# Will this change to a Trainium2 kernel pass its check?

The kernel runs 3 model parts in a row (ast, sdxl, stablelm) on the 8 cores of one Trainium2 chip. It is written with Tile and Bass and kept as a source tree under src/, which a build step joins into one file. The check builds it, runs it in the instruction-level simulator with the race detector on, and compares the outputs with a reference. The source before the change passes.

## The change

~~~diff
--- a/src/ast/layer.py
+++ b/src/ast/layer.py
@@ -16,7 +16,7 @@
         x = p.x_in if i == 0 else p.x
         qkv(k, p, i, x, pieces, warm)
         p.ones = zero_row(k, p.Q)
-        attend(k, p, HEADS, window=(22, 31)[i], filler=constants if i == 1 else None)
+        attend(k, p, HEADS, window=(22, 31)[i], before=constants if i == 1 else None)
         if i == 1:
             sdxl.load_wide(k, ("b_o",))
         pieces = out(k, p, i)
--- a/src/common/attend.py
+++ b/src/common/attend.py
@@ -1,7 +1,7 @@
 from src.common.dims import ACTF, ALU, AXIS, BF16, HEAD, P, SCALE, UNIT
 from src.common.heads import mix_plan
 V_COLS = HEAD + 2
-def attend(k, p, heads, window, filler=None, gelu_next=True):
+def attend(k, p, heads, window, before=None, after=None):
     ex, nc = k.exchange, k.nc
     att = Attention(k, heads, p)
     k.stream.window(window, p.got["v"])
@@ -11,14 +11,16 @@
         ex.send("mix", mix_plan(heads, u, p.mixT, p.mix_in))
     ready_qk = [p.got["k"], p.got["q"], (k.pool, p.ones), (k.act, k.act.at)]
     ex.sent("mix").wait(nc.scalar, ex.sent("mix").at)
-    if filler:
-        filler()
-    k.warm(3 if filler else 10, k.arena.banks[7])
+    if before:
+        before()
+    k.warm(3 if before else 10, k.arena.banks[7])
     att.run(ready_qk, [p.got["v"]], after_unit)
     p.got["mix"] = ex.got("mix", 8 * heads.slots)
-    if gelu_next:
+    if after:
+        after()
+    else:
         nc.scalar.preload_act_table(ACTF.Gelu_apprx_tanh)
-    k.warm(8, k.arena.banks[5])
+        k.warm(8, k.arena.banks[5])
 class Attention:
     def __init__(self, k, heads, p):
         self.k, self.h = k, heads
--- a/src/sdxl/cross_attention.py
+++ b/src/sdxl/cross_attention.py
@@ -10,10 +10,8 @@
     nc, cols = k.nc, p.cols
     sources = [(p.x[:, a:z], tally, mark) for a, z, tally, mark in pieces]
     g, b = (lambda c: cols.get("g_c", c)), (lambda c: cols.get("b_c", c))
-    filler = lambda: memory.keys_values(k, p)
-    ready = layer_norm(k, p.x, sources, EPS, CHUNKS, g, b, k.arena.banks[6:8], on_act=3, filler=filler)
-    memory.send(k, p)
-    for tally, mark in ready:
+    filler = lambda: k.warm(10, k.arena.banks[5])
+    for tally, mark in layer_norm(k, p.x, sources, EPS, CHUNKS, g, b, k.arena.banks[6:8], on_act=3, filler=filler):
         tally.wait(nc.tensor, mark)
     for half, bank in enumerate(k.arena.banks[0:2]):
         w = k.stream.use(f"sdxl_cq{half}")
@@ -109,7 +107,6 @@
     k.pool.wait(nc.tensor, k.pool.at)
     queries(k, p, pieces)
     tally, mark = p.got["memory"]
-    k.stream.window(39, (tally, mark))
     tally.wait(nc.tensor, mark)
     spread = memory.spread_values(k, p)
     k.exchange.sent("mix").wait(nc.vector, k.exchange.sent("mix").at)
--- a/src/sdxl/layer.py
+++ b/src/sdxl/layer.py
@@ -11,7 +11,7 @@
     qkv(k, p, y0, pieces)
     p.ones = zero_row(k, p.Q)
     gather()
-    attend(k, p, HEADS, window=66, gelu_next=False)
+    attend(k, p, HEADS, window=58, before=lambda: memory.keys(k, p), after=lambda: memory.values(k, p))
     p.load_wide(k, ("b_co", "b_down"))
     memory.clear_q2(k, p)
     return out(k, p, y0)
--- a/src/sdxl/memory.py
+++ b/src/sdxl/memory.py
@@ -29,11 +29,8 @@
         k.act.tick(nc.scalar.copy(dst, out.rearrange("p (c m) -> p c m", c=8)))
         bank.give(k.act)
     p.memT_mark = k.act.at
-def keys_values(k, p):
+def keys(k, p):
     turn(k, p)
-    keys(k, p)
-    values(k, p)
-def keys(k, p):
     nc, bank = k.nc, k.arena.banks[4]
     w = k.stream.use("sdxl_ck")
     k.act.wait(nc.tensor, p.memT_mark)
@@ -60,9 +57,7 @@
     k.pe.wait(nc.scalar, m)
     k.act.tick(nc.scalar.copy(p.v_own[:], bank.ap[:, :OWN_KV]))
     bank.give(k.act)
-    p.v_own_mark = k.act.at
-def send(k, p):
-    k.act.wait(k.nc.gpsimd, p.v_own_mark)
+    k.act.wait(nc.gpsimd, k.act.at)
     k.exchange.send("memory", lambda me, to: key_moves(p, me) + value_moves(p, me))
     p.got["memory"] = k.exchange.got("memory", 8)
 def cuts(start, count, *steps):
--- a/src/sdxl/self_attention.py
+++ b/src/sdxl/self_attention.py
@@ -17,7 +17,7 @@
     )
     pieces = pieces + [(0, WIDTH - WRAP, *pieces[-1][2:])]
     share(k, p, norm, y0, pieces, lambda: k.warm(10, k.arena.banks[5]), buffer=p.h_pair, blocks=WRAP // 128)
-    k.stream.window(13, p.got["pair_a"])
+    k.stream.window(23, p.got["pair_a"])
     k.warm(9, k.arena.banks[5])
     for tally, mark in [*p.h_ready, p.got["pair_a"]]:
         tally.wait(k.nc.tensor, mark)
@@ -30,7 +30,7 @@
     k.dve.tick(nc.vector.tensor_tensor(p.xb[:, :WRAP], y0[:, :], bias[:, :WRAP], op=ALU.add))
     m = k.dve.tick(nc.vector.tensor_tensor(p.xb[:, WRAP:], y0[:, : WIDTH - WRAP], bias[:, WRAP:], op=ALU.add))
     tally, mark = p.got["mix"]
-    k.stream.window(26, (tally, mark))
+    k.stream.window(65, (tally, mark), p.got["memory"])
     tally.wait(nc.tensor, mark)
     ex.sent("y0").wait(nc.vector, ex.sent("y0").at)
     return project(k, p, "sdxl_o", p.mix_in, CHUNKS, PIECES, k.arena.banks[0:4], m)
~~~

## Review

The diff moves the memory key and value work from cross attention into the sdxl self attention and changes stream windows. This listing is to find out which files src/ holds.

~~~text
$ wc -l src/*
     1 src/NAME
    36 src/ast/attention.py
     8 src/ast/config.py
    28 src/ast/layer.py
    60 src/ast/mlp.py
    69 src/ast/plan.py
   206 src/build.py
   112 src/common/arena.py
   155 src/common/attend.py
    14 src/common/chip.py
    62 src/common/consts.py
    47 src/common/core.py
    15 src/common/dims.py
    78 src/common/exchange.py
    71 src/common/heads.py
    85 src/common/mlp.py
    74 src/common/norm.py
    11 src/common/proj.py
    75 src/common/qkv.py
    20 src/common/residual.py
    26 src/common/section.py
   103 src/common/stream.py
    26 src/common/tally.py
    26 src/main.py
    71 src/schedule.py
    10 src/sdxl/config.py
   144 src/sdxl/cross_attention.py
    23 src/sdxl/layer.py
    85 src/sdxl/memory.py
    87 src/sdxl/mlp.py
    70 src/sdxl/plan.py
    36 src/sdxl/self_attention.py
    99 src/stablelm/attention.py
    16 src/stablelm/config.py
    73 src/stablelm/heads.py
    35 src/stablelm/inputs.py
    33 src/stablelm/layer.py
    28 src/stablelm/output.py
   101 src/stablelm/plan.py
    33 src/stablelm/weights.py
  2352 total
~~~

The listing showed src/sdxl/memory.py at 85 lines, and the diff moves the calls of its functions. This read is to find out which banks, tallies and buffers keys, values and send use.

~~~text
$ cat -n src/sdxl/memory.py | sed -n '1,80p'
1	from src.common.dims import BF16, HEAD, P
2	from src.sdxl.config import CHUNKS, MEM, MEM_CHUNKS, OWN_KV
3	def constants(k, p):
4	    nc = k.nc
5	    def pool(emit):
6	        k.pool.wait(nc.gpsimd, k.pool.at)
7	        k.pool.tick(emit())
8	    pool(lambda: nc.gpsimd.memset(p.Vc[:, :, HEAD], 1.0))
9	    pool(lambda: nc.gpsimd.memset(p.nmcT[:], 0.0))
10	    pool(lambda: nc.gpsimd.tensor_copy(p.onehot[:], k.ident[:, 0:4].unsqueeze(2).to_broadcast([P, 4, P])))
11	def clear_q2(k, p):
12	    nc = k.nc
13	    k.pe.wait(nc.gpsimd, k.pe.at)
14	    for side, rows in ((0, slice(HEAD, P)), (1, slice(0, HEAD))):
15	        k.pool.wait(nc.gpsimd, k.pool.at)
16	        k.pool.tick(nc.gpsimd.memset(p.q2[rows, :, side, :], 0.0))
17	def turn(k, p):
18	    nc, banks = k.nc, k.arena.banks
19	    k.loaded("mem", nc.tensor)
20	    for h in range(2):
21	        bank = banks[4 + h]
22	        bank.claim(nc.tensor)
23	        out = bank.ap.bitcast(BF16)
24	        for j in range(8):
25	            c = 8 * h + j
26	            ins = nc.tensor.transpose(out[:, j * P : (j + 1) * P], p.mem[:, c * P : (c + 1) * P], k.ident[:])
27	        k.pe.wait(nc.scalar, k.pe.tick(ins))
28	        dst = p.memT[:, 8 * h : 8 * h + 8, :]
29	        k.act.tick(nc.scalar.copy(dst, out.rearrange("p (c m) -> p c m", c=8)))
30	        bank.give(k.act)
31	    p.memT_mark = k.act.at
32	def keys_values(k, p):
33	    turn(k, p)
34	    keys(k, p)
35	    values(k, p)
36	def keys(k, p):
37	    nc, bank = k.nc, k.arena.banks[4]
38	    w = k.stream.use("sdxl_ck")
39	    k.act.wait(nc.tensor, p.memT_mark)
40	    bank.claim(nc.tensor)
41	    for rows, col in ((P, 0), (OWN_KV - P, P)):
42	        for c in range(MEM_CHUNKS):
43	            ins = nc.tensor.matmul(
44	                bank.ap[:rows, col : col + MEM], lhsT=w[:, c, col : col + rows], rhs=p.memT[:, c, :], start=c == 0, stop=c == MEM_CHUNKS - 1
45	            )
46	    m = k.pe.tick(ins)
47	    k.stream.release("sdxl_ck", m)
48	    k.pe.wait(nc.scalar, m)
49	    k.act.tick(nc.scalar.copy(p.k_own[:, 0, :], bank.ap[:, :MEM]))
50	    k.act.tick(nc.scalar.copy(p.k_own[: OWN_KV - P, 1, :], bank.ap[: OWN_KV - P, MEM : 2 * MEM]))
51	    bank.give(k.act)
52	def values(k, p):
53	    nc, bank = k.nc, k.arena.banks[5]
54	    w = k.stream.use("sdxl_cv")
55	    bank.claim(nc.tensor)
56	    for c in range(MEM_CHUNKS):
57	        ins = nc.tensor.matmul(bank.ap[:, :OWN_KV], lhsT=p.memT[:, c, :], rhs=w[:, c, :], start=c == 0, stop=c == MEM_CHUNKS - 1)
58	    m = k.pe.tick(ins)
59	    k.stream.release("sdxl_cv", m)
60	    k.pe.wait(nc.scalar, m)
61	    k.act.tick(nc.scalar.copy(p.v_own[:], bank.ap[:, :OWN_KV]))
62	    bank.give(k.act)
63	    p.v_own_mark = k.act.at
64	def send(k, p):
65	    k.act.wait(k.nc.gpsimd, p.v_own_mark)
66	    k.exchange.send("memory", lambda me, to: key_moves(p, me) + value_moves(p, me))
67	    p.got["memory"] = k.exchange.got("memory", 8)
68	def cuts(start, count, *steps):
69	    edges = {0, count}
70	    for origin, step in steps:
71	        edges |= {e for e in range(1, count) if (start + e - origin) % step == 0}
72	    edges = sorted(edges)
73	    return [(a, b - a) for a, b in zip(edges, edges[1:])]
74	def key_moves(p, me):
75	    out, first = [], OWN_KV * me
76	    for s, n in cuts(first, OWN_KV, (0, P), (first, P)):
77	        g = first + s
78	        out.append((p.k_own[s % P : s % P + n, s // P, :], p.KTc[g % P : g % P + n, g // P, :]))
79	    return out
80	def value_moves(p, me):
~~~

The file listing gave src/common/stream.py 103 lines, and the change alters several window calls. This read is to find out how a window orders weight loads and what bounds the number in it.

~~~text
$ cat -n src/common/stream.py | sed -n '1,80p'
1	from src.common.arena import RING
2	from src.common.chip import ARMS, rank_of
3	from src.common.dims import HEAD, P
4	from src.common.tally import Tally
5	STEP = 3200
6	AHEAD = 4
7	class Entry:
8	    def __init__(self, name, src, chunks, cols):
9	        self.name, self.src, self.chunks, self.cols = name, src, chunks, cols
10	        self.bytes = 2 * chunks * cols
11	        self.offset = self.ap = None
12	        self.marks = []
13	        self.freed = None
14	class HalfEntry(Entry):
15	    def __init__(self, name, w, chunks, heads):
16	        self.w, self.widths = w, [n * HEAD for _, n in heads.runs[0]]
17	        self.firsts = [[first * HEAD for first, _ in half] for half in heads.runs]
18	        super().__init__(name, None, chunks, sum(self.widths))
19	class Side:
20	    def __init__(self, name, emit, size):
21	        self.name, self.emit, self.bytes = name, emit, size
22	class Stream:
23	    def __init__(self, k):
24	        self.k, self.nc, self.eng = k, k.nc, k.nc.sync
25	        self.sems = [Tally(k.tc, f"load{i}") for i in range(2 * AHEAD)]
26	        self.queue, self.resident, self.by_name, self.late = [], [], {}, []
27	        self.head = 0
28	        self.steps = []
29	    def add(self, items):
30	        self.queue += items
31	        for e in items:
32	            assert e.name not in self.by_name, e.name
33	            self.by_name[e.name] = e
34	    def use(self, name, eng=None):
35	        e = self.by_name[name]
36	        while e.ap is None:
37	            self.late.append(self.queue[0].name)
38	            assert self._next(), f"{name}: the ring is too small for this order"
39	        for tally, mark in e.marks:
40	            tally.wait(eng or self.nc.tensor, mark)
41	        return e.ap
42	    def release(self, name, mark=None):
43	        self.by_name[name].freed = self.k.pe.at if mark is None else mark
44	    def window(self, kilobytes, *after):
45	        left = 1024 * kilobytes
46	        while self.queue and self.queue[0].bytes <= left:
47	            size = self.queue[0].bytes
48	            for tally, mark in after:
49	                tally.wait(self.eng, mark)
50	            if not self._next():
51	                return
52	            left -= size
53	    def _next(self):
54	        e = self.queue[0]
55	        if isinstance(e, Side):
56	            self.queue.pop(0)
57	            e.emit()
58	            return True
59	        at = self.head if self.head + e.bytes <= RING else 0
60	        over = [r for r in self.resident if r.offset < at + e.bytes and r.offset + r.bytes > at]
61	        if any(r.freed is None for r in over):
62	            return False
63	        self.queue.pop(0)
64	        for r in over:
65	            self.k.pe.wait(self.eng, r.freed)
66	        self.resident = [r for r in self.resident if r not in over] + [e]
67	        e.offset = at
68	        flat = self.k.arena.ring[:, at // 2 : at // 2 + e.bytes // 2]
69	        e.ap = flat.rearrange("p (c m) -> p c m", c=e.chunks)
70	        step = max(1, STEP // (2 * e.cols))
71	        for c in range(0, e.chunks, step):
72	            part = slice(c, min(c + step, e.chunks))
73	            if isinstance(e, HalfEntry):
74	                self._step(lambda rank: self._half(e, part, rank % 2), by_rank=True, loads=2)
75	            else:
76	                self._step(lambda rank: [(e.ap[:, part], e.src[:, part])])
77	        e.marks = self.steps[-AHEAD:]
78	        self.head = at + e.bytes
79	        return True
80	    def _half(self, e, part, half):
~~~

The stream takes RING from src/common/arena.py. This read is to find out how the arena holds the ring and the placed tiles.

~~~text
$ cat -n src/common/arena.py | sed -n '1,80p'
1	from src.common.dims import BANK, BF16, F32, P
2	from src.common.tally import Slot
3	RING = 91 * 1024
4	KEPT = RING
5	KEPT_PLAN = dict(
6	    ident=(0, 256),
7	    cols=(256, 1024),
8	    wide=(1280, 9216),
9	    x=(10496, 5120),
10	    xb=(15616, 5120),
11	    xn=(20736, 2560),
12	    hT=(23296, 1920),
13	    mix_in=(25216, 1920),
14	    stats=(27136, 192),
15	    small=(27328, 64),
16	    nm2=(27392, 64),
17	    nmb=(27456, 64),
18	    recs=(27520, 64),
19	    onehot=(27584, 1024),
20	    nmc=(28608, 64),
21	    nmcT=(28672, 1152),
22	    kvc=(29824, 832),
23	    lm_tables=(30656, 512),
24	    lm_cos=(31168, 672),
25	    lm_sin=(31840, 672),
26	    lm_masks=(32512, 512),
27	    idle=(33024, 1024),
28	    lm_shift=(34048, 32),
29	    lm_bias=(34080, 32),
30	)
31	KEPT_BYTES = 34112
32	SHARED = KEPT + KEPT_BYTES
33	SHARED_PLAN = dict(
34	    qT=(0, 1920),
35	    kT=(1920, 1920),
36	    v=(3840, 2560),
37	    Q=(6400, 3840),
38	    K=(10240, 4608),
39	    V=(14848, 3840),
40	    PT0=(18688, 4608),
41	    PT1=(23296, 4608),
42	    mixT=(27904, 2304),
43	    mixn0=(30208, 384),
44	    mixn1=(30592, 384),
45	    scratch=(30976, 2304),
46	    KTc=(33280, 2560),
47	    Vs=(18688, 2560),
48	    Vc=(35840, 3840),
49	    sdxl_hT=(57600, 3840),
50	    mem=(62208, 4096),
51	    memT=(49920, 4096),
52	    q2=(21760, 3840),
53	    PTc=(39680, 3840),
54	    mix_tok=(27904, 2560),
55	    hT_all=(49920, 7680),
56	    sdxl_part=(21760, 7680),
57	    ast_hT=(39680, 2304),
58	    ast_hid=(41984, 4608),
59	    ast_part=(46592, 1536),
60	    ast_sums=(48128, 1536),
61	    sums_in=(39680, 10240),
62	    hid=(57600, 7680),
63	    act0=(65280, 768),
64	    act1=(66048, 768),
65	    lm_hT=(0, 7680),
66	    lm_xres=(12288, 1536),
67	    lm_mix_all=(13824, 10240),
68	    lm_q=(24064, 1344),
69	    lm_k=(25408, 1344),
70	    lm_t0=(26752, 1344),
71	    lm_t1=(28096, 1344),
72	    lm_spun0=(29440, 1344),
73	    lm_spun1=(30784, 1344),
74	    lm_Q=(32128, 2688),
75	    lm_K=(34816, 2688),
76	    lm_PT0=(37504, 1920),
77	    lm_PT1=(39424, 1920),
78	    lm_V=(41344, 1600),
79	    lm_mix=(42944, 1536),
80	    lm_mixT=(44480, 1280),
~~~

The diff puts keys and values around the attention run inside the common attend function. This read is to find out which banks, semaphores and engines that run uses and where the mix exchange is set up.

~~~text
$ cat -n src/common/attend.py | sed -n '1,80p'
1	from src.common.dims import ACTF, ALU, AXIS, BF16, HEAD, P, SCALE, UNIT
2	from src.common.heads import mix_plan
3	V_COLS = HEAD + 2
4	def attend(k, p, heads, window, filler=None, gelu_next=True):
5	    ex, nc = k.exchange, k.nc
6	    att = Attention(k, heads, p)
7	    k.stream.window(window, p.got["v"])
8	    def after_unit(u):
9	        ex.drain("k", "q", "v")
10	        k.act.wait(nc.gpsimd, k.act.at)
11	        ex.send("mix", mix_plan(heads, u, p.mixT, p.mix_in))
12	    ready_qk = [p.got["k"], p.got["q"], (k.pool, p.ones), (k.act, k.act.at)]
13	    ex.sent("mix").wait(nc.scalar, ex.sent("mix").at)
14	    if filler:
15	        filler()
16	    k.warm(3 if filler else 10, k.arena.banks[7])
17	    att.run(ready_qk, [p.got["v"]], after_unit)
18	    p.got["mix"] = ex.got("mix", 8 * heads.slots)
19	    if gelu_next:
20	        nc.scalar.preload_act_table(ACTF.Gelu_apprx_tanh)
21	    k.warm(8, k.arena.banks[5])
22	class Attention:
23	    def __init__(self, k, heads, p):
24	        self.k, self.h = k, heads
25	        self.Q, self.K, self.V, self.mixT, self.PT, self.mixn = p.Q, p.K, p.V, p.mixT, p.PT, p.mixn
26	        b = k.arena.banks
27	        self.s_banks, self.t_banks, self.a_bank, self.r_bank = b[0:2], [b[2:4], b[4:6]], b[6], b[7]
28	        self.nm2, self.nmb, self.recs = p.maxima
29	        self.row_marks, self.t_marks, self.norm_marks = {}, {}, {}
30	    def run(self, ready_qk, ready_v, after_unit):
31	        nc = self.k.nc
32	        self.ready_v, self.after_unit = ready_v, after_unit
33	        for tally, mark in ready_qk:
34	            tally.wait(nc.tensor, mark)
35	        last = len(self.h.units) - 1
36	        steps = [(u, tb, half) for u in range(last + 1) for tb in range(3) for half in range(2)]
37	        def scores(n, warm=0):
38	            for s in steps[:n]:
39	                self.score(*s)
40	                self.k.warm(warm, self.a_bank, P)
41	            del steps[:n]
42	        scores(6, warm=1)
43	        self.row(0)
44	        scores(2)
45	        lag = None
46	        for u in range(last + 1):
47	            for j in range(3):
48	                self.probs(u, j)
49	                scores(1 if (u, j) > (0, 0) else 2)
50	                if lag is not None:
51	                    self.values(*lag)
52	                lag = (u, j)
53	                if j == 1 and u < last:
54	                    self.row(u + 1)
55	                if j == 2 and u > 0:
56	                    self.turn(u - 1)
57	                scores(1)
58	        self.values(*lag)
59	        self.turn(last)
60	    def score(self, u, tb, half):
61	        k, nc = self.k, self.k.nc
62	        slot, q0, _ = self.h.units[u]
63	        bank = self.s_banks[half]
64	        bank.claim(nc.tensor)
65	        q = self.Q[:, q0 + tb * P : q0 + (tb + 1) * P]
66	        m = k.pe.tick(nc.tensor.matmul(bank.ap[:, :UNIT], lhsT=q, rhs=self.K[:, slot, half * UNIT : (half + 1) * UNIT], start=True, stop=True))
67	        k.pe.wait(nc.vector, m)
68	        k.dve.tick(nc.vector.tensor_reduce(self.nm2[:, u % 2, tb, half : half + 1], bank.ap[:, :UNIT], axis=AXIS.X, op=ALU.max, negate=True))
69	        bank.give(k.dve)
70	        if (tb, half) == (2, 1):
71	            k.dve.wait(nc.vector, k.dve.at)
72	            if u >= 2:
73	                k.pe.wait(nc.vector, self.row_marks[u - 2][0])
74	            nm = self.nm2[:, u % 2]
75	            k.dve.tick(nc.vector.tensor_tensor(self.nmb[:, u % 2, 0:3], nm[:, :, 0], nm[:, :, 1], op=ALU.min))
76	            self.row_marks[u] = [None, k.dve.at]
77	    def row(self, u):
78	        k, nc = self.k, self.k.nc
79	        _, q0, _ = self.h.units[u]
80	        k.dve.wait(nc.tensor, self.row_marks[u][1])
~~~

The memory send goes through k.exchange, and the change moves it before out. This read is to find out how send, sent, got and drain count and order their increments.

~~~text
$ cat -n src/common/exchange.py | sed -n '1,78p'
1	from concourse import bass
2	from src.common.chip import ARMS, ENGINES, FAR, NEAR, place_of, rank_of
3	from src.common.dims import CORES
4	from src.common.tally import Tally
5	PORTS = 32
6	class Exchange:
7	    def __init__(self, k):
8	        self.k, self.nc = k, k.nc
9	        self.arrivals, self.departures = {}, {}
10	    def arrived(self, name):
11	        if name not in self.arrivals:
12	            self.arrivals[name] = Tally(self.k.tc, f"arrived_{name}")
13	        return self.arrivals[name]
14	    def sent(self, name):
15	        if name not in self.departures:
16	            self.departures[name] = Tally(self.k.tc, f"sent_{name}")
17	        return self.departures[name]
18	    def send(self, name, plan, distances=range(CORES), ends=None):
19	        ends = ends or (lambda d: name)
20	        for d in distances:
21	            self.arrived(ends(d))
22	        counts, idle = set(), []
23	        for arm in self.nc.gpsimd.switch_core_id(n=ARMS):
24	            me = rank_of(arm)
25	            transfers = []
26	            for mask, group in ((NEAR, range(0, 4)), (FAR, range(4, 8))):
27	                pieces = []
28	                for d in distances:
29	                    if d not in group:
30	                        continue
31	                    moves = plan(me, me ^ d)
32	                    end = dict(write_sem=self.arrived(ends(d)).sem, **place_of(arm, me ^ d))
33	                    moves = [m for src, dst in moves for m in cut(src, dst)]
34	                    if mask == FAR:
35	                        moves = moves[len(moves) // 2 :] + moves[: len(moves) // 2]
36	                    pieces += [([src], [bass.Dst(dst, **end)]) for src, dst in moves]
37	                if pieces:
38	                    transfers.append(bass.RemoteDMATransfer(dma_engine_mask=mask, pieces=pieces))
39	            if transfers:
40	                self.nc.gpsimd.remote_dma_fused(transfers, local_sem=self.sent(name).sem)
41	                counts.add(ENGINES * len(transfers))
42	            else:
43	                idle.append(rank_of(arm))
44	        assert len(counts) == 1, (name, counts)
45	        if idle:
46	            for arm in self.nc.gpsimd.switch_core_id(n=ARMS):
47	                if rank_of(arm) in idle:
48	                    self.nc.gpsimd.sem_inc(self.sent(name).sem, max(counts))
49	        self.sent(name).expect(counts.pop())
50	    def spread(self, name, src, slot):
51	        self.send(name, lambda me, to: [(src, slot(me))], distances=(2, 4, 6, 1), ends=lambda d: f"{name}{d}")
52	        for arm in self.nc.vector.switch_core_id(n=ARMS):
53	            self.nc.vector.tensor_copy(slot(rank_of(arm)), src).then_inc(self.k.dve.sem, 1)
54	        self.k.dve.expect(1)
55	        marks = [(self.k.dve, self.k.dve.at), self.got(f"{name}1", 1)]
56	        for d in (2, 4, 6):
57	            tally, mark = self.got(f"{name}{d}", 1)
58	            marks.append((tally, mark))
59	            tally.wait(self.nc.gpsimd, mark)
60	            self.send(f"{name}_on", lambda me, to, d=d: [(slot(me ^ d), slot(me ^ d))], distances=(1,))
61	        return marks + [self.got(f"{name}_on", 3)]
62	    def reached(self, eng, marks, halfway):
63	        tally, mark = marks[2]
64	        tally.wait(eng, mark)
65	        halfway()
66	        for tally, mark in marks:
67	            tally.wait(eng, mark)
68	    def got(self, name, senders):
69	        return self.arrived(name), self.arrived(name).expect(ENGINES * senders)
70	    def drain(self, *names):
71	        for name, tally in self.departures.items():
72	            if not names or name in names:
73	                tally.wait(self.nc.gpsimd, tally.at)
74	def cut(src, dst):
75	    side = dst if "SB" in str(dst.space) else src
76	    first, n = side.start_partition(), side.shape[0]
77	    edges = [0] + [e for e in range(1, n) if (first + e) % PORTS == 0] + [n]
78	    return [(src[a:z], dst[a:z]) for a, z in zip(edges, edges[1:])]
~~~

The arena puts Vs and PT0 both at 18688 of SHARED, and send is ordered by local tallies and exchange marks. This read is to find out which units write and read PT0 and when the last read happens.

~~~text
$ cat -n src/common/attend.py | sed -n '80,155p'
80	        k.dve.wait(nc.tensor, self.row_marks[u][1])
81	        self.r_bank.claim(nc.tensor)
82	        out = self.r_bank.ap[HEAD : HEAD + 1]
83	        for tb in range(3):
84	            ins = nc.tensor.matmul(out[:, tb * P : (tb + 1) * P], lhsT=self.nmb[:, u % 2, tb : tb + 1], rhs=k.ident[:], start=True, stop=True)
85	        m = self.row_marks[u][0] = k.pe.tick(ins)
86	        k.pe.wait(nc.scalar, m)
87	        self.row_marks[u][1] = k.act.tick(nc.scalar.copy(self.Q[HEAD : HEAD + 1, q0 : q0 + UNIT], out[:, :UNIT]))
88	        self.r_bank.give(k.act)
89	    def probs(self, u, j):
90	        k, nc = self.k, self.k.nc
91	        slot, q0, _ = self.h.units[u]
92	        if j == 0:
93	            k.act.wait(nc.tensor, self.row_marks[u][1])
94	        pair = self.t_banks[(3 * u + j) % 2]
95	        for i, bank in enumerate(pair):
96	            bank.claim(nc.tensor)
97	            keys = self.K[:, slot, (2 * j + i) * P : (2 * j + i + 1) * P]
98	            ins = nc.tensor.matmul(bank.ap[:, :UNIT], lhsT=keys, rhs=self.Q[:, q0 : q0 + UNIT], start=True, stop=True)
99	        k.pe.wait(nc.scalar, k.pe.tick(ins))
100	        first = 2 + 2 * ((3 * u + j) % 2)
101	        src = k.arena.psum[:, first : first + 2, :UNIT]
102	        pt = self.PT[u % 2]
103	        if j == 0:
104	            pt.claim(nc.scalar)
105	        self.t_marks[u, j] = k.act.tick(nc.scalar.activation(pt.ap[:, 2 * j : 2 * j + 2, :], src, ACTF.Exp, scale=SCALE))
106	        for bank in pair:
107	            bank.give(k.act)
108	    def values(self, u, j):
109	        k, nc = self.k, self.k.nc
110	        slot, _, _ = self.h.units[u]
111	        if (u, j) == (0, 0):
112	            for tally, mark in self.ready_v:
113	                tally.wait(nc.tensor, mark)
114	        if j == 0:
115	            self.a_bank.claim(nc.tensor)
116	        k.act.wait(nc.tensor, self.t_marks[u, j])
117	        pt, n = self.PT[u % 2], HEAD + 1
118	        for c in (2 * j, 2 * j + 1):
119	            v = self.V[:, c, V_COLS * slot : V_COLS * slot + n]
120	            for tb in range(3):
121	                ins = nc.tensor.matmul(
122	                    self.a_bank.ap[:, tb * n : (tb + 1) * n],
123	                    lhsT=pt.ap[:, c, tb * P : (tb + 1) * P],
124	                    rhs=v,
125	                    start=(c, tb) == (0, 0),
126	                    stop=c == 5,
127	                    skip_group_check=True,
128	                )
129	        if j < 2:
130	            return
131	        k.pe.wait(nc.vector, k.pe.tick(ins))
132	        pt.give(k.pe)
133	        sums = self.a_bank.ap[:, : 3 * n].rearrange("t (b n) -> t b n", b=3)
134	        rec = self.recs[:, u % 2, 0:3]
135	        k.dve.wait(nc.vector, k.dve.tick(nc.vector.reciprocal(rec, sums[:, :, HEAD])))
136	        mixn = self.mixn[u % 2]
137	        mixn.claim(nc.vector)
138	        k.dve.tick(nc.vector.tensor_tensor(mixn.ap, sums[:, :, :HEAD], rec.unsqueeze(2).to_broadcast([P, 3, HEAD]), op=ALU.mult))
139	        self.a_bank.give(k.dve)
140	        self.norm_marks[u] = k.dve.at
141	    def turn(self, u):
142	        k, nc = self.k, self.k.nc
143	        slot, q0, _ = self.h.units[u]
144	        rows = self.h.mix_rows(slot)
145	        k.dve.wait(nc.tensor, self.norm_marks[u])
146	        self.r_bank.claim(nc.tensor)
147	        out, mixn = self.r_bank.ap.bitcast(BF16)[rows], self.mixn[u % 2]
148	        for tb in range(3):
149	            ins = nc.tensor.transpose(out[:, tb * P : (tb + 1) * P], mixn.ap[:, tb, :], k.ident[:])
150	        k.pe.wait(nc.scalar, k.pe.tick(ins))
151	        mixn.give(k.pe)
152	        at = self.h.mix_col(slot) + (q0 - 2 * slot * UNIT)
153	        k.act.tick(nc.scalar.copy(self.mixT[rows, at : at + UNIT], out[:, :UNIT]))
154	        self.r_bank.give(k.act)
155	        self.after_unit(u)
~~~

The diff changes two windows in the sdxl self attention. This read is to find out the waits in the pair exchange and in out.

~~~text
$ cat -n src/sdxl/self_attention.py | sed -n '1,36p'
1	from src.common.dims import ALU
2	from src.common.mlp import Norm, share
3	from src.common.qkv import Split, kqv
4	from src.common.residual import project
5	from src.sdxl.config import CHUNKS, EPS, HEADS, PIECES, WIDTH
6	WRAP = 768
7	def qkv(k, p, y0, pieces):
8	    cols = p.cols
9	    norm = Norm(
10	        CHUNKS,
11	        EPS,
12	        lambda c: cols.get("g_a", c),
13	        lambda c: cols.get("b_a", c),
14	        on_act=3,
15	        groups=(((0, 1), "pair_a"),),
16	        targets=lambda b: [b, b + 6] if b < 4 else [b],
17	    )
18	    pieces = pieces + [(0, WIDTH - WRAP, *pieces[-1][2:])]
19	    share(k, p, norm, y0, pieces, lambda: k.warm(10, k.arena.banks[5]), buffer=p.h_pair, blocks=WRAP // 128)
20	    k.stream.window(13, p.got["pair_a"])
21	    k.warm(9, k.arena.banks[5])
22	    for tally, mark in [*p.h_ready, p.got["pair_a"]]:
23	        tally.wait(k.nc.tensor, mark)
24	    kqv(k, p, Split("sdxl", HEADS, CHUNKS, blocks=(2, 2, 1), pieces=((0, 320), (320, 320))))
25	def out(k, p, y0):
26	    nc, ex = k.nc, k.exchange
27	    bias = p.wide_of("b_o")
28	    k.loaded("sdxl_b_o", nc.vector)
29	    k.dve.wait(nc.vector, p.x_mark)
30	    k.dve.tick(nc.vector.tensor_tensor(p.xb[:, :WRAP], y0[:, :], bias[:, :WRAP], op=ALU.add))
31	    m = k.dve.tick(nc.vector.tensor_tensor(p.xb[:, WRAP:], y0[:, : WIDTH - WRAP], bias[:, WRAP:], op=ALU.add))
32	    tally, mark = p.got["mix"]
33	    k.stream.window(26, (tally, mark))
34	    tally.wait(nc.tensor, mark)
35	    ex.sent("y0").wait(nc.vector, ex.sent("y0").at)
36	    return project(k, p, "sdxl_o", p.mix_in, CHUNKS, PIECES, k.arena.banks[0:4], m)
~~~

Open hazards are Vs over PT0, early KTc writes, ring order and bank reuse. This read is to find out how many attention units one core runs.

~~~text
$ cat -n src/common/heads.py | sed -n '1,71p'
1	from src.common.dims import CORES, HALF, HEAD, OWN, P, TOKENS, UNIT
2	class Heads:
3	    def __init__(self, full, runs):
4	        self.full, self.slots, self.runs = full, full + 1, runs
5	        self.halves = [[h for first, n in half for h in range(first, first + n)] for half in runs]
6	        for rank in range(CORES):
7	            assert {self.half(self.head(rank, s)) for s in range(self.slots)} == {0, 1}
8	        self.units = [(f, 2 * f * UNIT + h * UNIT, range(4 * h, 4 * h + 4)) for f in range(full) for h in (0, 1)]
9	        self.units.append((full, 2 * full * UNIT, range(CORES)))
10	    def head(self, rank, slot):
11	        return CORES * slot + rank if slot < self.full else CORES * slot + rank // 2
12	    def half(self, head):
13	        return 0 if head in self.halves[0] else 1
14	    def made_by(self, me, to):
15	        mine = self.halves[me % 2]
16	        return [(s, mine.index(self.head(to, s))) for s in range(self.slots) if self.head(to, s) in mine]
17	    def queries(self, rank, slot):
18	        return (0, OWN) if slot < self.full else (rank % 2 * HALF, HALF)
19	    def mix_col(self, slot):
20	        return TOKENS if slot == 2 else 0
21	    def mix_rows(self, slot):
22	        return slice(HEAD, P) if slot == 1 else slice(0, HEAD)
23	def rows_of(head):
24	    return slice(head % 2 * HEAD, head % 2 * HEAD + HEAD)
25	def token_runs(rank, first=0, count=OWN, at=None):
26	    start = OWN * rank + first if at is None else at
27	    out, done = [], 0
28	    while done < count:
29	        chunk, p = divmod(start + done, P)
30	        n = min(count - done, P - p)
31	        out.append((first + done, n, chunk, p))
32	        done += n
33	    return out
34	def k_plan(h, kT, K):
35	    def plan(me, to):
36	        out = []
37	        for s, i in h.made_by(me, to):
38	            for group, rank in enumerate((me, me ^ 1)):
39	                src = kT[rows_of(i), i // 2, group * OWN : (group + 1) * OWN]
40	                out.append((src, K[0:HEAD, s, OWN * rank : OWN * (rank + 1)]))
41	        return out
42	    return plan
43	def q_plan(h, qT, Q):
44	    def plan(me, to):
45	        out = []
46	        for s, i in h.made_by(me, to):
47	            first, n = h.queries(to, s)
48	            for group, rank in enumerate((me, me ^ 1)):
49	                at, col = group * OWN + first, 2 * s * UNIT + n * rank
50	                out.append((qT[rows_of(i), i // 2, at : at + n], Q[0:HEAD, col : col + n]))
51	        return out
52	    return plan
53	def v_plan(h, v, V):
54	    def plan(me, to):
55	        out = []
56	        for s, i in h.made_by(me, to):
57	            col = (HEAD + 2) * s
58	            for group, rank in enumerate((me, me ^ 1)):
59	                for row, n, chunk, p in token_runs(rank):
60	                    out.append((v[row : row + n, group, i * HEAD : (i + 1) * HEAD], V[p : p + n, chunk, col : col + HEAD]))
61	        return out
62	    return plan
63	def mix_plan(h, unit, mixT, mix_in):
64	    slot, _, ranks = h.units[unit]
65	    def plan(me, to):
66	        if to not in ranks:
67	            return []
68	        head, (first, n) = h.head(me, slot), h.queries(me, slot)
69	        at = h.mix_col(slot) + n * to
70	        return [(mixT[h.mix_rows(slot), at : at + n], mix_in[rows_of(head), head // 2, first : first + n])]
71	    return plan
~~~

The sdxl self attention takes HEADS and CHUNKS, and memory.py takes MEM and OWN_KV, from the sdxl config, whose values those lines did not show. This read is to find out these numbers for the ring sizes and for the unit count.

~~~text
$ cat -n src/sdxl/config.py | sed -n '1,10p'
1	from src.common.heads import Heads
2	WIDTH = 1280
3	CHUNKS = 10
4	OWN_BLOCKS = 10
5	MEM = 128
6	MEM_CHUNKS = 16
7	OWN_KV = 160
8	EPS = 1e-5
9	HEADS = Heads(full=2, runs=(((0, 8), (16, 2)), ((8, 8), (18, 2))))
10	PIECES = tuple((str(i // 2), 320 * (i % 2), 320 * i, 320) for i in range(4))
~~~

The self attention lines call kqv after the window that the change sets to 23. This read is to find out where k, q and v are released in the ring, what kqv waits for, and what the k, q and v arrivals can order across cores.

~~~text
$ cat -n src/common/qkv.py | sed -n '1,75p'
1	from src.common.dims import ALU, OWN, P
2	from src.common.heads import k_plan, q_plan, v_plan
3	PAIR = 2 * OWN
4	class Split:
5	    def __init__(self, layer, heads, chunks, blocks, pieces, bias=None, v_bias=None):
6	        self.layer, self.heads, self.chunks, self.blocks, self.pieces = layer, heads, chunks, blocks, pieces
7	        self.bias, self.v_bias = bias, v_bias
8	def kqv(k, p, s):
9	    nc, banks = k.nc, k.arena.banks
10	    at = 0
11	    for name, out in (("k", p.kT), ("q", p.qT)):
12	        channel_blocks(k, p, s, name, out, [banks[(at + n) % 6] for n in range(len(s.blocks))])
13	        at += len(s.blocks)
14	        plan = k_plan(s.heads, p.kT, p.K) if name == "k" else q_plan(s.heads, p.qT, p.Q)
15	        k.exchange.send(name, plan)
16	        p.got[name] = k.exchange.got(name, 8)
17	    w = k.stream.use(f"{s.layer}_v")
18	    n = 0
19	    for group in range(2):
20	        for first, cols in s.pieces:
21	            bank = banks[(6 + n) % 8]
22	            bank.claim(nc.tensor)
23	            for c in range(s.chunks):
24	                ins = nc.tensor.matmul(
25	                    bank.ap[:OWN, :cols], lhsT=p.h_pair[:, group, c, :], rhs=w[:, c, first : first + cols], start=c == 0, stop=c == s.chunks - 1
26	                )
27	            m = k.pe.tick(ins)
28	            act = s.v_bias is None and n % 2 == 1
29	            eng, tally = (nc.scalar, k.act) if act else (nc.vector, k.dve)
30	            k.pe.wait(eng, m)
31	            if n < 2:
32	                k.exchange.sent("v").wait(eng, k.exchange.sent("v").at)
33	            dst, src = p.v[:, group, first : first + cols], bank.ap[:OWN, :cols]
34	            if act:
35	                k.act.tick(nc.scalar.copy(dst, src))
36	            elif s.v_bias is None:
37	                k.dve.tick(nc.vector.tensor_copy(dst, src))
38	            else:
39	                k.dve.tick(nc.vector.tensor_tensor(dst, src, s.v_bias(first, cols), op=ALU.add))
40	            bank.give(tally)
41	            n += 1
42	    k.stream.release(f"{s.layer}_v")
43	    p.h_pair_read = (k.pe, k.pe.at)
44	    k.dve.wait(nc.gpsimd, k.dve.at)
45	    k.act.wait(nc.gpsimd, k.act.at)
46	    k.exchange.send("v", v_plan(s.heads, p.v, p.V))
47	    p.got["v"] = k.exchange.got("v", 8)
48	def channel_blocks(k, p, s, name, out, banks):
49	    nc, first = k.nc, 0
50	    w = k.stream.use(f"{s.layer}_{name}")
51	    for n, bank in zip(s.blocks, banks):
52	        bank.claim(nc.tensor)
53	        for j in range(n):
54	            col = (first + j) * P
55	            dst = bank.ap[:, j * PAIR : (j + 1) * PAIR].rearrange("p (g n) -> p g n", g=2)
56	            for c in range(s.chunks):
57	                ins = nc.tensor.matmul(dst, lhsT=w[:, c, col : col + P], rhs=p.h_pair[:, :, c, :], start=c == 0, stop=c == s.chunks - 1)
58	        m = k.pe.tick(ins)
59	        act = s.bias is None and name == "q"
60	        eng, tally = (nc.scalar, k.act) if act else (nc.vector, k.dve)
61	        k.pe.wait(eng, m)
62	        if first == 0:
63	            k.exchange.sent(name).wait(eng, k.exchange.sent(name).at)
64	        dst, src = out[:, first : first + n, :], bank.ap[:, : n * PAIR].rearrange("p (j n) -> p j n", j=n)
65	        if act:
66	            k.act.tick(nc.scalar.copy(dst, src))
67	        elif s.bias is None:
68	            k.dve.tick(nc.vector.tensor_copy(dst, src))
69	        else:
70	            bias = s.bias(name, first, n).unsqueeze(2).to_broadcast([P, n, PAIR])
71	            k.dve.tick(nc.vector.tensor_tensor(dst, src, bias, op=ALU.add))
72	        bank.give(tally)
73	        first += n
74	    k.stream.release(f"{s.layer}_{name}")
75	    tally.wait(nc.gpsimd, tally.at)
~~~

The heads file gave five units for full=2, so unit 4 takes PT0. The memory rows showed the moved sends reach remote KTc. This search is to find out which lines in src/ name Vs, KTc, v_own, k_own or the PT tiles.

~~~text
$ grep -rnE '\bVs\b|KTc|v_own|k_own|PT0|\.PT\b|kvc' src
src/sdxl/plan.py:35:        self.Q, self.K, self.V, self.PT, self.mixn, self.mix_in = ast.Q, ast.K, ast.V, ast.PT, ast.mixn, ast.mix_in
src/sdxl/plan.py:40:        self.k_own = a.kept("kvc", [P, 2, MEM], BF16, tag="k_own")
src/sdxl/plan.py:41:        self.v_own = a.put("v_own", [MEM, OWN_KV], BF16, KEPT + KEPT_PLAN["kvc"][0] + 512)
src/sdxl/plan.py:42:        self.KTc = a.shared("KTc", [P, CHUNKS, MEM], BF16)
src/sdxl/plan.py:43:        self.Vs = a.shared("Vs", [MEM, WIDTH], BF16)
src/sdxl/memory.py:49:    k.act.tick(nc.scalar.copy(p.k_own[:, 0, :], bank.ap[:, :MEM]))
src/sdxl/memory.py:50:    k.act.tick(nc.scalar.copy(p.k_own[: OWN_KV - P, 1, :], bank.ap[: OWN_KV - P, MEM : 2 * MEM]))
src/sdxl/memory.py:61:    k.act.tick(nc.scalar.copy(p.v_own[:], bank.ap[:, :OWN_KV]))
src/sdxl/memory.py:63:    p.v_own_mark = k.act.at
src/sdxl/memory.py:65:    k.act.wait(k.nc.gpsimd, p.v_own_mark)
src/sdxl/memory.py:78:        out.append((p.k_own[s % P : s % P + n, s // P, :], p.KTc[g % P : g % P + n, g // P, :]))
src/sdxl/memory.py:81:    return [(p.v_own[:], p.Vs[:, OWN_KV * me : OWN_KV * (me + 1)])]
src/sdxl/memory.py:85:    return k.dve.tick(k.nc.vector.tensor_copy(p.Vc[:, :, :HEAD], p.Vs[:].rearrange("m (h e) -> m h e", e=HEAD)))
src/sdxl/cross_attention.py:38:        ins = nc.tensor.matmul(bank.ap[:OWN, j * MEM : (j + 1) * MEM], lhsT=p.q2[:, pair, side, :], rhs=p.KTc[:, pair, :], start=True, stop=True)
src/sdxl/cross_attention.py:68:            nc.tensor.matmul(out, lhsT=p.KTc[:, pair, :], rhs=p.q2[:, pair].rearrange("p s n -> p (s n)"), start=True, stop=False)
src/common/arena.py:22:    kvc=(29824, 832),
src/common/arena.py:40:    PT0=(18688, 4608),
src/common/arena.py:46:    KTc=(33280, 2560),
src/common/arena.py:47:    Vs=(18688, 2560),
src/common/arena.py:76:    lm_PT0=(37504, 1920),
src/common/attend.py:25:        self.Q, self.K, self.V, self.mixT, self.PT, self.mixn = p.Q, p.K, p.V, p.mixT, p.PT, p.mixn
src/common/attend.py:102:        pt = self.PT[u % 2]
src/common/attend.py:117:        pt, n = self.PT[u % 2], HEAD + 1
src/ast/plan.py:44:        self.PT = [Slot(a.shared(f"PT{i}", [P, 6, UNIT], BF16)[:]) for i in range(2)]
src/stablelm/plan.py:41:        self.PT = [Slot(a.shared(f"lm_PT{i}", [P, 3, POSITIONS], BF16)[:]) for i in range(2)]
src/stablelm/attention.py:30:    pt = p.PT[h % 2]
src/stablelm/attention.py:46:    bank, pt = k.arena.banks[5 + h % 2], p.PT[h % 2]
~~~

The search showed v_own going to remote Vs, and the sdxl plan takes PT from the ast plan. Vs is not moved by the change. Vs over PT0 is the heaviest hazard. The check is to show whether the changed kernel passes.

## Verdict

1. The change runs memory.keys before and memory.values after the sdxl attention; values now sends k_own and v_own to all cores at once (memory.py 66, 81).
2. Vs and PT0 both start at 18688 of SHARED (arena.py 40, 47); Vs has 2560 bytes, PT0 4608. HEADS has full=2, so heads.py 8-9 gives five units, and unit 4 takes PT[0] (attend.py 102, 117).
3. Before, the send followed out, whose tensor wait on got mix (self_attention.py 32-34) covers 8 * slots arrivals. Each core sends its last mix after its last PT0 read (turn(last), attend.py 58-59, 155), so each receiver was finished with PT0.
4. Now the sender waits for its own act tally, and for its own departures of k, q, v. A peer's k, q and v sends do not wait for that peer's attention. Nothing orders a peer's unit 4 exp writes and matmul reads of PT0 before a faster core's write to its Vs: the race should fire.
5. KTc at 33280 starts where scratch ends (30976 + 2304), and lm_K there is likely later: likely closed. Banks 4 and 5 are claimed (memory.py 22, 40, 55).
6. Ring: _next waits for freed marks (stream.py 64-65); k, q, v are released in kqv. Sync's wait for memory needs sends that do not wait for mix: a cycle is unlikely.

Forecast: data race.

## The check

~~~text
tile_stack_ast_sdxl_stablelm.py: 38 modules, 2179 lines
E   concourse.bass_interp.WorkerRaceCondition: Worker process crashed during simulation: 3 (exit code 1), 4 (exit code 1), 6 (exit code 1), 8 (exit code 1)
E   Worker 3 raised bass_rust.RaceCondition: Multi-core race on timed_kernel/Vs_143: prior op issued by core 2, current op issued by core 5 (detected on core 2)
E   WRITE(timed_kernel/Vs_143) without proper synchronization with prior op READ(timed_kernel/PT0_119) which is core 2 PE instruction #1129, but this WRITE is only synchronized with core 2 PE instructions through #909.
E   Prior Instruction I-22066 :  PE Matmult wait:S[act_done]>=98 out=[dt.float32@psum_set+3072:[[4096, 128], [1, 65]]] in=[dt.bfloat16@timed_kernel/V_111_set+528:[[1188, 128], [1, 65]], dt.bfloat16@timed_kernel/PT0_119_set+768:[[2304, 128], [1, 128]]] start_tensor_calc=False stop_tensor_calc=False tile_size=(128, 128) tile_position=(0, 0)  layer=timed_kernel
E   Current Instruction I-22642 :  PL RemoteDMAHostgenTriggerAnt out=[dt.bfloat16@timed_kernel/KTc_142_set+41728:[[1280, 32], [1, 128]], dt.bfloat16@timed_kernel/KTc_142_set+82688:[[1280, 32], [1, 128]], dt.bfloat16@timed_kernel/KTc_142_set+123648:[[1280, 32], [1, 128]], dt.bfloat16@timed_kernel/KTc_142_set+896:[[1280, 32], [1, 128]], dt.bfloat16@timed_kernel/KTc_142_set+41856:[[1280, 32], [1, 128]], dt.bfloat16@timed_kernel/Vs_143_set+800:[[1280, 32], [1, 160]], dt.bfloat16@timed_kernel/Vs_143_set+41760:[[1280, 32], [1, 160]], dt.bfloat16@timed_kernel/Vs_143_set+82720:[[1280, 32], [1, 160]], dt.bfloat16@timed_kernel/Vs_143_set+123680:[[1280, 32], [1, 160]], dt.bfloat16@timed_kernel/KTc_142_set+41728:[[1280, 32], [1, 128]], dt.bfloat16@timed_kernel/KTc_142_set+82688:[[1280, 32], [1, 128]], dt.bfloat16@timed_kernel/KTc_142_set+123648:[[1280, 32], [1, 128]], dt.bfloat16@timed_kernel/KTc_142_set+896:[[1280, 32], [1, 128]], dt.bfloat16@timed_kernel/KTc_142_set+41856:[[1280, 32], [1, 128]], dt.bfloat16@timed_kernel/Vs_143_set+800:[[1280, 32], [1, 160]], dt.bfloat16@timed_kernel/Vs_143_set
E   Prior READ AP: PhysicalAccessPattern(ap=[[2304, 128], [1, 128]], offset=768, dtype=dt.bfloat16, dynamic_ap_info=None, memref='timed_kernel/PT0_119', memsetref='timed_kernel/PT0_119_set', shape_register=None, bass_ap=None)
E   Current WRITE AP: PhysicalAccessPattern(ap=[[1280, 32], [1, 160]], offset=800, dtype=dt.bfloat16, dynamic_ap_info=None, memref='timed_kernel/Vs_143', memsetref='timed_kernel/Vs_143_set', shape_register=None, bass_ap=None)
E   Shadow view of prior READ:476
E   Shadow view of current WRITE:1568
E   Prior Instruction Traceback:
E     File "test_sim_stack_ast_sdxl_stablelm.py", line 1161, in test_tile_stack_ast_sdxl_stablelm
E       _rtest()
E     File "test_sim_stack_ast_sdxl_stablelm.py", line 867, in test_tile_stack_ast_sdxl_stablelm
E       _ret = tile_stack_ast_sdxl_stablelm_kernel(tc, ins, outs)
E     File "src/main.py:26, in tile_stack_ast_sdxl_stablelm_kernel
E       schedule__run(tc, ins, outs)
E     File "src/schedule.py:48, in schedule__run
E       pieces = sdxl_layer__attention(k, s, a.y0, pieces, a.x_mark, lambda: ast_layer__gather(k, a, y0_all))
E     File "src/sdxl/layer.py:14, in sdxl_layer__attention
E       common_attend__attend(k, p, sdxl_config__HEADS, window=58, before=lambda: sdxl_memory__keys(k, p), after=lambda: sdxl_memory__values(k, p))
E     File "src/common/attend.py:17, in common_attend__attend
E       att.run(ready_qk, [p.got["v"]], after_unit)
E     File "src/common/attend.py:53, in run
E       self.values(*lag)
E     File "src/common/attend.py:123, in values
E       ins = nc.tensor.matmul(
E   Current Instruction Traceback:
E     File "test_sim_stack_ast_sdxl_stablelm.py", line 1161, in test_tile_stack_ast_sdxl_stablelm
E       _rtest()
E     File "test_sim_stack_ast_sdxl_stablelm.py", line 867, in test_tile_stack_ast_sdxl_stablelm
E       _ret = tile_stack_ast_sdxl_stablelm_kernel(tc, ins, outs)
E     File "src/main.py:26, in tile_stack_ast_sdxl_stablelm_kernel
E       schedule__run(tc,
E   (The other workers' errors are in this exception's `raised`, and on stderr.)
1 failed
~~~

## Finding the cause

The check gave a data race: core 5's write to Vs on core 2 is unordered with core 2's PE read of PT0. A place for Vs that every core has left by then is one way out. This read is to find out how share uses the h_pair buffer.

~~~text
$ cat -n src/common/mlp.py | sed -n '1,80p'
1	from src.common.dims import ACTF, ALU, OWN, P
2	from src.common.norm import layer_norm
3	class Norm:
4	    def __init__(self, chunks, eps, gain, shift, on_act, groups, lands_on=(), **layer_norm):
5	        self.chunks, self.eps, self.gain, self.shift, self.on_act = chunks, eps, gain, shift, on_act
6	        self.groups, self.lands_on, self.layer_norm = groups, lands_on, layer_norm
7	class Mlp:
8	    def __init__(self, layer, chunks, blocks, gated, bias, wide, norm, entry, windows):
9	        self.layer, self.chunks, self.blocks, self.gated = layer, chunks, blocks, gated
10	        self.bias, self.wide, self.groups, self.norm, self.entry, self.windows = bias, wide, norm.groups, norm, entry, windows
11	        self.width = chunks * P
12	def share(k, p, c, x, pieces, filler=None, buffer=None, blocks=None):
13	    nc, ex = k.nc, k.exchange
14	    sources = [(x[:, a:z], tally, mark) for a, z, tally, mark in pieces]
15	    buffer = p.hT_all if buffer is None else buffer
16	    out, sent = buffer[:, 0], ex.sent(c.groups[-1][1])
17	    for eng in (nc.vector, nc.scalar):
18	        sent.wait(eng, sent.at)
19	        if p.h_pair_read:
20	            p.h_pair_read[0].wait(eng, p.h_pair_read[1])
21	    p.h_ready = layer_norm(k, x, sources, c.eps, blocks or c.chunks, c.gain, c.shift, k.arena.banks[6:8], c.on_act, out=out, filler=filler, **c.layer_norm)
22	    for tally, mark in p.h_ready:
23	        tally.wait(nc.gpsimd, mark)
24	    if c.lands_on:
25	        ex.drain(*c.lands_on)
26	    src = out.rearrange("p c n -> p (c n)")
27	    names = {s: name for slots, name in c.groups for s in slots if s}
28	    to_slot = lambda me, to: [(src, buffer[:, me ^ to].rearrange("p c n -> p (c n)"))]
29	    ex.send(c.groups[-1][1], to_slot, distances=list(names), ends=lambda d: names[d])
30	    for slots, name in c.groups:
31	        p.got[name] = ex.got(name, sum(1 for s in slots if s))
32	def biased(k, p, c):
33	    k.loaded(c.wide[0], k.nc.vector)
34	    return k.dve.tick(k.nc.vector.tensor_tensor(p.xb[:, : c.width], p.x[:, : c.width], c.wide[1], op=ALU.add))
35	def hidden(k, p, c):
36	    nc, banks = k.nc, k.arena.banks
37	    unit = 0
38	    k.warm(8, banks[5])
39	    names = ("gate", "up") if c.gated else ("up",)
40	    for tally, mark in p.h_ready:
41	        tally.wait(nc.tensor, mark)
42	    for slots, got in c.groups:
43	        tally, mark = p.got[got]
44	        tally.wait(nc.tensor, mark)
45	        if c.windows.get(got):
46	            k.stream.window(c.windows[got], (tally, mark))
47	        n = len(slots)
48	        cols = slice(slots[0] * OWN, (slots[-1] + 1) * OWN)
49	        for m in range(c.blocks):
50	            out = p.hid[:, m, cols]
51	            for i, name in enumerate(names):
52	                bank = banks[(len(names) * unit + i) % 6]
53	                entry, block, last = c.entry(name, m)
54	                w = k.stream.use(entry)
55	                bank.claim(nc.tensor)
56	                for j in range(c.chunks):
57	                    ins = nc.tensor.matmul(
58	                        bank.ap[:, : n * OWN].rearrange("p (r n) -> p r n", r=n),
59	                        lhsT=w[:, j, block * P : (block + 1) * P],
60	                        rhs=p.hT_all[:, slots[0] : slots[-1] + 1, j, :],
61	                        start=j == 0,
62	                        stop=j == c.chunks - 1,
63	                    )
64	                mark = k.pe.tick(ins)
65	                if last and slots is c.groups[-1][0]:
66	                    k.stream.release(entry, mark)
67	                bias, src = c.bias(name, m), bank.ap[:, : n * OWN]
68	                if i == 0:
69	                    act = p.acts[unit % 2] if c.gated else None
70	                    k.pe.wait(nc.scalar, mark)
71	                    if c.gated:
72	                        act.claim(nc.scalar)
73	                    a = k.act.tick(nc.scalar.activation(act.ap[:, : n * OWN] if c.gated else out, src, ACTF.Gelu_apprx_tanh, bias=bias))
74	                    bank.give(k.act)
75	                else:
76	                    k.pe.wait(nc.vector, mark)
77	                    k.act.wait(nc.vector, a)
78	                    k.dve.tick(nc.vector.scalar_tensor_tensor(out, src, bias, act.ap[:, : n * OWN], ALU.add, ALU.mult))
79	                    bank.give(k.dve)
80	                    act.give(k.dve)
~~~

The bytes from 57600 belong to sdxl_hT and later to hid in the arena plan. This read is to find out who writes hid, and after what waits, and what the mlp writes to other cores.

~~~text
$ cat -n src/sdxl/mlp.py | sed -n '1,80p'
1	from src.common.dims import ALU, OWN, P
2	from src.common.heads import token_runs
3	from src.common.mlp import Mlp, Norm, biased, hidden, share
4	from src.sdxl.config import CHUNKS, EPS, OWN_BLOCKS, PIECES
5	ORDER = (2, 1, 0)
6	def mlp(k, p, pieces, after_share):
7	    cols = p.cols
8	    norm = Norm(
9	        CHUNKS,
10	        EPS,
11	        lambda c: cols.get("g_m", c),
12	        lambda c: cols.get("b_m", c),
13	        on_act=3,
14	        groups=(((0, 1), "pair"), ((2, 3), "die")),
15	        lands_on=("q", "k", "v", "mix", "memory"),
16	    )
17	    c = Mlp(
18	        "sdxl",
19	        CHUNKS,
20	        OWN_BLOCKS,
21	        gated=True,
22	        bias=lambda name, m: cols.get(f"b_{name}", m),
23	        wide=("sdxl_b_down", p.wide_of("b_down")),
24	        norm=norm,
25	        entry=lambda name, m: (f"sdxl_{name}{m // 5}", m % 5, m % 5 == 4),
26	        windows=dict(pair=13, die=60),
27	    )
28	    share(k, p, norm, p.x, pieces, lambda: k.warm(10, k.arena.banks[5]))
29	    after_share()
30	    xb_mark = biased(k, p, c)
31	    hidden(k, p, c)
32	    k.stream.window(17, (k.pe, k.pe.at))
33	    partial(k, p)
34	    return collect(k, p, xb_mark)
35	def partial(k, p):
36	    nc, banks = k.nc, k.arena.banks
37	    n = 0
38	    for tb in ORDER:
39	        for _, _, at, cols in PIECES:
40	            bank = banks[n % 6]
41	            bank.claim(nc.tensor)
42	            for m in range(OWN_BLOCKS):
43	                w = k.stream.use(f"sdxl_down{m // 5}")
44	                lhsT = p.hid[:, m, tb * P : (tb + 1) * P]
45	                ins = nc.tensor.matmul(bank.ap[:, :cols], lhsT=lhsT, rhs=w[:, m % 5, at : at + cols], start=m == 0, stop=m == OWN_BLOCKS - 1)
46	            eng, tally = ((nc.vector, k.dve), (nc.scalar, k.act))[n % 2]
47	            k.pe.wait(eng, k.pe.tick(ins))
48	            dst, src = p.part[:, tb, at : at + cols], bank.ap[:, :cols]
49	            tally.tick(nc.vector.tensor_copy(dst, src) if tally is k.dve else nc.scalar.copy(dst, src))
50	            bank.give(tally)
51	            n += 1
52	        for slot in (3, 2, 1):
53	            if OWN * slot // P == tb:
54	                for tally in (k.dve, k.act):
55	                    tally.wait(nc.gpsimd, tally.at)
56	                send_slot(k, p, slot)
57	    for i in range(2):
58	        k.stream.release(f"sdxl_down{i}")
59	def send_slot(k, p, slot):
60	    runs = token_runs(0, at=OWN * slot)
61	    moves = [(p.part[q : q + n, chunk, :], p.sums_in[row : row + n, slot, :]) for row, n, chunk, q in runs]
62	    k.exchange.send("sums", lambda me, to: moves, distances=(slot,), ends=lambda d: f"sums{d}")
63	def collect(k, p, xb_mark):
64	    nc, ex, out = k.nc, k.exchange, []
65	    got = {slot: ex.got(f"sums{slot}", 1) for slot in (3, 2, 1)}
66	    for tally in (k.dve, k.act):
67	        tally.wait(nc.tensor, tally.at)
68	    k.stream.window(9, *got.values())
69	    banks = k.arena.banks[0:4]
70	    for slot in (0, 3, 2, 1):
71	        if slot:
72	            tally, mark = got[slot]
73	            tally.wait(nc.tensor, mark)
74	        for (_, _, at, cols), bank in zip(PIECES, banks):
75	            part = slice(at, at + cols)
76	            if slot == 0:
77	                bank.claim(nc.tensor)
78	            rhs = p.sums_in[:, slot, part] if slot else p.part[:OWN, 0, part]
79	            ins = nc.tensor.matmul(bank.ap[:OWN, :cols], lhsT=k.ident[:OWN, :OWN], rhs=rhs, start=slot == 0, stop=slot == 1)
80	            if slot == 1:
~~~

The spread of Vs into Vc runs in cross, whose later lines have not been read. This read is to find out which engine waits for the spread before the mlp begins.

~~~text
$ cat -n src/sdxl/cross_attention.py | sed -n '80,144p'
80	        heads = slice(2 * first + 4 * half, 2 * first + 4 * half + 4)
81	        for j in range(4):
82	            h = heads.start + j
83	            ins = nc.tensor.matmul(bank.ap[:OWN, j * V_COLS : (j + 1) * V_COLS], lhsT=p.PTc[:, h, :], rhs=p.Vc[:, h, :V_COLS], start=True, stop=True)
84	        k.pe.wait(nc.vector, k.pe.tick(ins))
85	        src = bank.ap[:OWN, : 4 * V_COLS].rearrange("t (j e) -> t j e", j=4)
86	        rec = p.rec[:, heads]
87	        k.dve.wait(nc.vector, k.dve.tick(nc.vector.reciprocal(rec, src[:, :, HEAD])))
88	        wide = rec.unsqueeze(2).to_broadcast([OWN, 4, HEAD])
89	        k.dve.tick(nc.vector.tensor_tensor(p.mix_tok[:, heads, :], src[:, :, :HEAD], wide, op=ALU.mult))
90	        bank.give(k.dve)
91	    return k.dve.at
92	def turn(k, p, g, mark):
93	    nc, bank = k.nc, k.arena.banks[6]
94	    first, count = GROUPS[g]
95	    k.dve.wait(nc.tensor, mark)
96	    bank.claim(nc.tensor)
97	    out = bank.ap.bitcast(BF16)
98	    for j in range(count):
99	        src = p.mix_tok[:, 2 * (first + j) : 2 * (first + j) + 2, :].rearrange("t h e -> t (h e)")
100	        ins = nc.tensor.transpose(out[:, j * OWN : (j + 1) * OWN], src, k.ident[:OWN, :OWN])
101	    k.pe.wait(nc.scalar, k.pe.tick(ins))
102	    src = out[:, : count * OWN].rearrange("e (j t) -> e j t", j=count)
103	    k.act.tick(nc.scalar.copy(p.mix_in[:, first : first + count, :], src))
104	    bank.give(k.act)
105	def cross(k, p, pieces):
106	    nc = k.nc
107	    k.pool.wait(nc.tensor, k.pool.at)
108	    queries(k, p, pieces)
109	    tally, mark = p.got["memory"]
110	    tally.wait(nc.tensor, mark)
111	    spread = memory.spread_values(k, p)
112	    k.exchange.sent("mix").wait(nc.vector, k.exchange.sent("mix").at)
113	    k.pe.wait(nc.scalar, k.pe.at)
114	    def warm(n):
115	        k.warm(n, k.arena.banks[5])
116	    marks = [scores(k, p, 0), scores(k, p, 1)]
117	    warm(3)
118	    marks += [scores(k, p, 2), scores(k, p, 3)]
119	    rows = [maxima(k, p, 0, marks[1])]
120	    marks.append(scores(k, p, 4))
121	    warm(2)
122	    done = [probs(k, p, 0, rows[0])]
123	    rows.append(maxima(k, p, 1, marks[3]))
124	    rows.append(maxima(k, p, 2, marks[4]))
125	    warm(2)
126	    done.append(probs(k, p, 1, rows[1]))
127	    k.dve.wait(nc.tensor, spread)
128	    m = values(k, p, 0, done[0])
129	    done.append(probs(k, p, 2, rows[2]))
130	    nc.scalar.preload_act_table(ACTF.Gelu_apprx_tanh)
131	    warm(2)
132	    turn(k, p, 0, m)
133	    m = values(k, p, 1, done[1])
134	    turn(k, p, 1, m)
135	    warm(2)
136	    m = values(k, p, 2, done[2])
137	    k.loaded("sdxl_b_co", nc.vector)
138	    xb_mark = k.dve.tick(nc.vector.tensor_tensor(p.xb[:], p.x[:], p.wide_of("b_co"), op=ALU.add))
139	    turn(k, p, 2, m)
140	    k.act.wait(nc.tensor, k.act.at)
141	    return project(k, p, "sdxl_co", p.mix_in, CHUNKS, PIECES, k.arena.banks[0:4], xb_mark)
~~~

The plan gives h_pair the tile sdxl_hT, which the new place for Vs could reuse. This search is to find out the lines in src/ that name h_pair, hid or sdxl_hT.

~~~text
$ grep -rnE 'h_pair|\bhid\b|sdxl_hT|hT_all' src
src/sdxl/self_attention.py:19:    share(k, p, norm, y0, pieces, lambda: k.warm(10, k.arena.banks[5]), buffer=p.h_pair, blocks=WRAP // 128)
src/sdxl/mlp.py:44:                lhsT = p.hid[:, m, tb * P : (tb + 1) * P]
src/sdxl/plan.py:32:        self.h_pair, self.h_pair_read = a.shared("sdxl_hT", [P, 2, CHUNKS, OWN], BF16), None
src/sdxl/plan.py:52:        self.hT_all = a.shared("hT_all", [P, 4, CHUNKS, OWN], BF16)
src/sdxl/plan.py:54:        self.hid = a.shared("hid", [P, OWN_BLOCKS, 4 * OWN], BF16)
src/common/arena.py:49:    sdxl_hT=(57600, 3840),
src/common/arena.py:55:    hT_all=(49920, 7680),
src/common/arena.py:62:    hid=(57600, 7680),
src/common/mlp.py:15:    buffer = p.hT_all if buffer is None else buffer
src/common/mlp.py:19:        if p.h_pair_read:
src/common/mlp.py:20:            p.h_pair_read[0].wait(eng, p.h_pair_read[1])
src/common/mlp.py:50:            out = p.hid[:, m, cols]
src/common/mlp.py:60:                        rhs=p.hT_all[:, slots[0] : slots[-1] + 1, j, :],
src/common/mlp.py:82:    p.h_pair_read = (k.pe, k.pe.at)
src/common/qkv.py:25:                    bank.ap[:OWN, :cols], lhsT=p.h_pair[:, group, c, :], rhs=w[:, c, first : first + cols], start=c == 0, stop=c == s.chunks - 1
src/common/qkv.py:43:    p.h_pair_read = (k.pe, k.pe.at)
src/common/qkv.py:57:                ins = nc.tensor.matmul(dst, lhsT=w[:, c, col : col + P], rhs=p.h_pair[:, :, c, :], start=c == 0, stop=c == s.chunks - 1)
src/ast/mlp.py:26:        lhsT = p.hid[:, m, group * OWN : (group + 1) * OWN]
src/ast/plan.py:45:        self.hT_all = self.h_pair = a.shared("ast_hT", [P, 2, CHUNKS, OWN], BF16)
src/ast/plan.py:46:        self.h_pair_read = None
src/ast/plan.py:47:        self.hid = a.shared("ast_hid", [P, OWN_BLOCKS, 2 * OWN], BF16)
src/stablelm/inputs.py:18:    p.got["lm_h"] = ex.spread("lm_h", src, lambda r: p.hT_all[:, r].rearrange("p c n -> p (c n)"))
src/stablelm/plan.py:30:        self.hT_all = a.shared("lm_hT", [P, CORES, XN_CHUNKS, OWN], BF16)
src/stablelm/heads.py:14:            bank.ap[:, :PADDED].rearrange("p (r n) -> p r n", n=48), lhsT=w[:, c, b * P : (b + 1) * P], rhs=p.hT_all[:, :SENDERS, c, :], start=c == 0, stop=c == XN_CHUNKS - 1
~~~

clobber_nop is at line 180 of lib/concourse/bass_primitives_rust.pyi. This read is to find out what that stub says of it.

~~~text
$ cat -n lib/concourse/bass_primitives_rust.pyi | sed -n '170,215p'
(library or docs, not printed)
~~~

The printed output showed part of worker 3's message and named workers 4, 6 and 8 as crashed. This search is to find out whether the whole check output names races on other tiles.

~~~text
$ grep -rnE 'raised bass_rust|WRITE\(|READ\(|Multi-core race' check.log
32:bass_rust.RaceCondition: Multi-core race on timed_kernel/Vs_143: prior op issued by core 5, current op issued by core 7 (detected on core 5)
102:bass_rust.RaceCondition: Multi-core race on timed_kernel/Vs_143: prior op issued by core 2, current op issued by core 5 (detected on core 2)
172:bass_rust.RaceCondition: Multi-core race on timed_kernel/Vs_143: prior op issued by core 7, current op issued by core 5 (detected on core 7)
242:bass_rust.RaceCondition: Multi-core race on timed_kernel/Vs_143: prior op issued by core 3, current op issued by core 7 (detected on core 3)
311:E   Worker 3 raised bass_rust.RaceCondition: Multi-core race on timed_kernel/Vs_143: prior op issued by core 2, current op issued by core 5 (detected on core 2)
312:E   WRITE(timed_kernel/Vs_143) without proper synchronization with prior op READ(timed_kernel/PT0_119) which is core 2 PE instruction #1129, but this WRITE is only synchronized with core 2 PE instructions through #909.
~~~

The stub for clobber_nop states no effect and returns None; check.log names Vs in each race line, and PT0 in the one line with WRITE and READ that the search found. Bytes from 43520 to 46080 hold ast_hid before and sums_in after. This search is to find out what lm.clear writes in that range.

~~~text
$ grep -rnE 'def clear|clear_qk|memset|memzero' src/stablelm
src/stablelm/layer.py:8:def clear(k, p):
src/stablelm/layer.py:11:    pool(lambda: nc.gpsimd.memset(p.Q[:], 0.0))
src/stablelm/layer.py:12:    pool(lambda: nc.gpsimd.memset(p.K[:], 0.0))
src/stablelm/layer.py:13:    pool(lambda: nc.gpsimd.memset(p.K[HEAD : HEAD + 1], 1.0))
src/stablelm/layer.py:19:    nc_pool(k)(lambda: nc.gpsimd.memset(p.V[:, :, :, HEAD], 1.0))
src/stablelm/plan.py:79:            m = k.dve.tick(nc.vector.memset(p.anglesT[:], 1.0))
src/stablelm/plan.py:90:    pool(lambda: nc.gpsimd.memset(p.masks[:], 0.0))
~~~

The plan lists ast_hid from 41984 to 46592, so the earlier user of the bytes at 43520 is in the ast mlp. This read is to find out who reads ast_hid last and what follows it before the sdxl k, q and v.

~~~text
$ cat -n src/ast/mlp.py | sed -n '1,60p'
1	from src.ast.config import CHUNKS, EPS, OWN_BLOCKS, PIECES
2	from src.common.dims import ALU, OWN
3	from src.common.mlp import Mlp, Norm, biased, hidden, share
4	def mlp(k, p, i, pieces, last, filler):
5	    cols = p.cols
6	    norm = Norm(CHUNKS, EPS, lambda c: cols.get(("g_m", i), c), lambda c: cols.get(("b_m", i), c), on_act=2, groups=(((0, 1), "pair"),))
7	    c = Mlp(
8	        f"ast{i}",
9	        CHUNKS,
10	        OWN_BLOCKS,
11	        gated=False,
12	        bias=lambda name, m: cols.get(("b_up", i), m),
13	        wide=(f"b_down{i}", p.wide_of("b_down", i)),
14	        norm=norm,
15	        entry=lambda name, m: (f"ast{i}_up{m // CHUNKS}", m % CHUNKS, m % CHUNKS == CHUNKS - 1),
16	        windows=dict(pair=35),
17	    )
18	    share(k, p, norm, p.x, pieces, filler)
19	    xb_mark = biased(k, p, c)
20	    hidden(k, p, c)
21	    sibling(k, p, i)
22	    return own(k, p, i, xb_mark, p.y0 if last else p.x)
23	def product(k, p, i, group, bank, at, cols, stop):
24	    for m in range(OWN_BLOCKS):
25	        w = k.stream.use(f"ast{i}_down{m // CHUNKS}")
26	        lhsT = p.hid[:, m, group * OWN : (group + 1) * OWN]
27	        ins = k.nc.tensor.matmul(bank.ap[:OWN, :cols], lhsT=lhsT, rhs=w[:, m % CHUNKS, at : at + cols], start=m == 0, stop=stop and m == OWN_BLOCKS - 1)
28	    return ins
29	def sibling(k, p, i):
30	    nc, ex = k.nc, k.exchange
31	    ex.sent("sum").wait(nc.vector, ex.sent("sum").at)
32	    for (_, _, at, cols), bank in zip(PIECES, k.arena.banks[0:2]):
33	        bank.claim(nc.tensor)
34	        k.pe.wait(nc.vector, k.pe.tick(product(k, p, i, 1, bank, at, cols, True)))
35	        k.dve.tick(nc.vector.tensor_copy(p.part[:, at : at + cols], bank.ap[:OWN, :cols]))
36	        bank.give(k.dve)
37	    k.dve.wait(nc.gpsimd, k.dve.at)
38	    ex.send("sum", lambda me, to: [(p.part[:], p.sums_in[:])], distances=(1,))
39	    p.got["sum"] = ex.got("sum", 1)
40	def own(k, p, i, xb_mark, x):
41	    nc, out = k.nc, []
42	    banks = k.arena.banks[2:4]
43	    for (_, _, at, cols), bank in zip(PIECES, banks):
44	        bank.claim(nc.tensor)
45	        ins = product(k, p, i, 0, bank, at, cols, False)
46	    m = k.pe.tick(ins)
47	    for j in range(2):
48	        k.stream.release(f"ast{i}_down{j}", m)
49	    tally, mark = p.got["sum"]
50	    tally.wait(nc.tensor, mark)
51	    for (_, _, at, cols), bank in zip(PIECES, banks):
52	        part = slice(at, at + cols)
53	        ins = nc.tensor.matmul(bank.ap[:OWN, :cols], lhsT=k.ident[:OWN, :OWN], rhs=p.sums_in[:, part], start=False, stop=True)
54	        k.pe.wait(nc.vector, k.pe.tick(ins))
55	        k.dve.wait(nc.vector, xb_mark)
56	        m = k.dve.tick(nc.vector.tensor_tensor(x[:, part], bank.ap[:OWN, :cols], p.xb[:, part], op=ALU.add))
57	        bank.give(k.dve)
58	        out.append((at, at + cols, k.dve, m))
59	    p.x_mark = k.dve.at
60	    return out
~~~

The searches showed memsets of lm Q, K and V in src/stablelm/layer.py, and arena lines 74, 75 and 78 end these tiles by 42944; ast_hid is read by product in src/ast/mlp.py before y0 is made. This run is to find out whether Vs at 43520 cures the race.

The message names a WRITE of Vs on core 2 by core 5, unordered with core 2's PE read of PT0. src/common/arena.py lines 40 and 47 place both at 18688. The new after=lambda: memory.values(k, p) in src/sdxl/layer.py sends v_own as soon as the sender's own attention is finished. The sender knows of core 2 PE instructions through #909, but the read is #1129, in Attention.values (attend.py line 123). Before the change, the send came after out, which waited for the mix of all cores, so after each core's last PT0 read. Bytes 43520 to 46080 of SHARED hold ast_hid before the sdxl k, q and v sends, and sums_in after the spread of Vs.

~~~diff
--- a/src/common/arena.py
+++ b/src/common/arena.py
@@ -44,7 +44,7 @@
     mixn1=(30592, 384),
     scratch=(30976, 2304),
     KTc=(33280, 2560),
-    Vs=(18688, 2560),
+    Vs=(43520, 2560),
     Vc=(35840, 3840),
     sdxl_hT=(57600, 3840),
     mem=(62208, 4096),
~~~

The kernel will likely pass: early writes to Vs then meet ast_hid, whose reads precede each core's sdxl v send, and sums_in is written after the receiver has shared its mlp input, which follows its read of Vs. The early send stays.

~~~text
tile_stack_ast_sdxl_stablelm.py: 38 modules, 2179 lines
Relative error of output 0 in the simulator: 3.789e-03
Relative error of output 1 in the simulator: 4.636e-03
Relative error of output 2 in the simulator: 4.814e-03
1 passed
~~~

## Why

In src/common/arena.py, Vs and PT0 both started at 18688 of SHARED. Before the change, the send to Vs followed out, whose tensor wait on got mix covered the last mix of each core, sent after that core's last PT0 read. The change put the send into memory.values, called in attend after the sender's own attention and ahead of that wait. The race detector reported core 5's write to Vs on core 2 as synchronized with core 2's PE only through #909, while the PT0 read was #1129. With only Vs moved, to 43520, and the early send kept, the check passed, which bears this out. Here the write to Vs held over PT0's bytes behind the wait for every core's mix, failed there ahead of it, and held ahead of it once Vs lay apart from PT0.

Read before the verdict: src/sdxl/memory.py:1-80, src/common/stream.py:1-80, src/common/arena.py:1-80, src/common/attend.py:1-80, src/common/exchange.py:1-78, src/common/attend.py:80-155, src/sdxl/self_attention.py:1-36, src/common/heads.py:1-71, src/sdxl/config.py:1-10, src/common/qkv.py:1-75.
